# Will this change to a Trainium2 kernel pass its check?

The kernel runs 3 model parts in a row (aimv2, helium, llama1b) on the 8 cores of one Trainium2 chip. It is written with Tile and Bass and kept as a source tree under src/, which a build step joins into one file. The check builds it, runs it in the instruction-level simulator with the race detector on, and compares the outputs with a reference. The source before the change passes.

## The change

~~~diff
--- a/src/aimv2/mlp_up.py
+++ b/src/aimv2/mlp_up.py
@@ -12,10 +12,10 @@
             n = lane.add(lane.engine.tensor_scalar(w[:, i, :], w[:, i, :], g, None, ALU.mult))
         p.at["gained", id(w), i] = n
     lane.over(w)
-def squares(k, p, t):
+def squares(k, p, t, lane):
     x = p.x1R[t]
-    p.at["squared", t] = k.dve.add(k.nc.vector.tensor_tensor(p.sq[t][:], x[:], x[:], ALU.mult))
-    k.dve.over(x, p.sq[t])
+    p.at["squared", t] = lane.add(lane.engine.tensor_tensor(p.sq[t][:], x[:], x[:], ALU.mult))
+    lane.over(x, p.sq[t])
 def products(k, p, t, part):
     nc, i = k.nc, turn_of(t) % 2
     gate, up = k.bank[GATE[i]], k.bank[UP[i]]
--- a/src/aimv2/norm.py
+++ b/src/aimv2/norm.py
@@ -1,32 +1,33 @@
-from src.aimv2.config import EPS, KT, TILES, WIDTH
+from src.aimv2.config import EPS, KT, WIDTH
 from src.common import matmul, norms
 from src.common.arena import wide
 from src.common.types import P
 from src.common.warm import warm
-def run(k, p):
+def pair(k, p, first):
     nc, act, dve, pool, pe = k.nc, k.act, k.dve, k.pool, k.pe
-    squared = [act.add(norms.square_rows(nc, p.h[t][:], p.ssq[t][:], p.x[t][:], WIDTH)) for t in range(TILES)]
-    turned = []
-    def copy_out(lane, copy, t):
-        lane.wait(turned[t])
-        lane.add(copy(p.hT[:, :, t * P : (t + 1) * P], wide(k.bank[t])[:].rearrange("p (k c) -> p k c", k=KT)))
-        lane.over(k.bank[t], p.hT)
-    for t in range(TILES):
-        if t:
-            warm(k, 7, 2)
-        pool.wait(squared[t])
-        n = pool.add(norms.add_eps(nc.gpsimd, p.ssq[t][:], p.ssq[t][:], EPS))
-        pool.wait(n)
-        n = pool.add(norms.inverse_root(k, p.r[t][:], p.ssq[t][:]))
-        pool.over(p.ssq[t])
-        dve.wait(n)
-        n = dve.add(norms.scale_rows(nc, nc.vector, p.h[t][:], p.x[t][:], p.r[t][:]))
-        dve.over(p.x[t], p.r[t])
-        pe.wait(n)
-        out = wide(k.bank[t])[:].rearrange("p (k c) -> p k c", k=KT)
-        turned.append(pe.add(matmul.turn_blocks(nc, out, p.h[t], k.consts.ident, matmul.even_blocks(KT))))
-        pe.over(p.h[t])
-        if t:
-            copy_out(dve, nc.vector.tensor_copy, t - 1)
-    copy_out(act, nc.scalar.copy, TILES - 1)
+    i, tiles = first // 2, (first, first + 1)
+    mean, r = p.ssq[i], p.r[i]
+    a = act.add(norms.square_rows(nc, p.h[first][:], mean[:, 0:1], p.x[first][:], WIDTH))
+    b = dve.add(norms.square_rows_with_eps(nc, p.h[first + 1][:], mean[:, 1:2], p.x[first + 1][:], WIDTH, EPS))
+    dve.wait(a)
+    n = dve.add(norms.add_eps(nc.vector, mean[:, 0:1], mean[:, 0:1], EPS))
+    pool.wait(b, n)
+    n = pool.add(norms.inverse_root(k, r[:], mean[:]))
+    pool.over(mean)
+    dve.wait(n)
+    for j, t in enumerate(tiles):
+        p.at["scaled", t] = dve.add(norms.scale_rows(nc, nc.vector, p.h[t][:], p.x[t][:], r[:, j : j + 1]))
+    dve.over(p.x[first], p.x[first + 1], r)
+def turn(k, p, t, lane):
+    bank = k.bank[t]
+    out = wide(bank)[:].rearrange("p (k c) -> p k c", k=KT)
+    k.pe.wait(p.at["scaled", t])
+    n = k.pe.add(matmul.turn_blocks(k.nc, out, p.h[t], k.consts.ident, matmul.even_blocks(KT)))
+    k.pe.over(p.h[t])
+    warm(k, 7, 1)
+    lane.wait(n)
+    dst = p.hT[:, :, t * P : (t + 1) * P]
+    inst = k.nc.scalar.copy(dst, out) if lane is k.act else k.nc.vector.tensor_copy(dst, out)
+    p.at["turned", t] = lane.add(inst)
+    lane.over(bank, p.hT)
 
--- a/src/aimv2/plan.py
+++ b/src/aimv2/plan.py
@@ -34,8 +34,8 @@
     **per(TILES, "x1s", [P, P], BF16),
     **per(TILES, "ys", [P, P], BF16),
     **per(TILES, "yn", [P, P], BF16),
-    **per(TILES, "ssq", [P, 1], F32),
-    **per(TILES, "r", [P, 1], F32),
+    **per(TILES // 2, "ssq", [P, 2], F32),
+    **per(TILES // 2, "r", [P, 2], F32),
     **per(TILES, "nmax", [P, 1], F32),
     **per(TILES, "rsum", [P, 1], F32),
     **per(TILES, "rinv", [P, 1], F32),
--- a/src/aimv2/qkv.py
+++ b/src/aimv2/qkv.py
@@ -1,16 +1,22 @@
 from src.aimv2.config import KT, SCALE, TILES
 from src.common.types import ACT, ALU, P
 Q, K, V = 4, 5, 6
+def gains(k, p, lane, tiles):
+    for i in tiles:
+        tensor = (p.w1a, p.w1b)[i // 4]
+        w, g = tensor[:, i % 4, :, :], k.consts.gains1[:, i : i + 1]
+        inst = k.nc.scalar.activation(w, w, ACT.Copy, scale=g) if lane is k.act else k.nc.vector.tensor_scalar(w, w, g, None, ALU.mult)
+        p.at["gained", i] = lane.add(inst)
+        lane.over(tensor)
 def products(k, p):
-    nc, dve, pe = k.nc, k.dve, k.pe
+    nc, pe = k.nc, k.pe
     q, kk, v = k.bank[Q], k.bank[K], k.bank[V]
     values = v[:].rearrange("p (t c) -> p t c", t=TILES)
-    k.take(dve, "gains1")
     k.take(pe, Q, K, V)
+    pe.wait(*(p.at["turned", t] for t in range(TILES)))
     for i in range(KT):
         w = (p.w1a, p.w1b)[i // 4][:, i % 4, :, :]
-        n = dve.add(nc.vector.tensor_scalar(w, w, k.consts.gains1[:, i : i + 1], None, ALU.mult))
-        pe.wait(n)
+        pe.wait(p.at["gained", i])
         one = dict(start=i == 0, stop=i == KT - 1)
         p.at["asked"] = pe.add(nc.tensor.matmul(q[:], w[:, 0, :], p.hT[:, i, :], **one))
         p.at["keyed"] = pe.add(nc.tensor.matmul(kk[:], w[:, 1, :], p.hT[:, i, :], **one))
--- a/src/common/norms.py
+++ b/src/common/norms.py
@@ -1,6 +1,8 @@
 from src.common.types import ACT, ALU
 def square_rows(nc, junk, ssq, x, width):
     return nc.scalar.activation(junk, x, ACT.Square, scale=width**-0.5, accum_out=ssq)
+def square_rows_with_eps(nc, junk, mean, x, width, eps):
+    return nc.vector.tensor_tensor_reduce(junk, x, x, 1.0 / width, eps, ALU.mult, ALU.add, mean)
 def add_eps(engine, out, mean, eps):
     return engine.tensor_scalar(out, mean, eps, None, ALU.add)
 def inverse_root(k, r, shifted):
--- a/src/helium/loads.py
+++ b/src/helium/loads.py
@@ -1,13 +1,14 @@
 from src.common.types import P
 from src.helium.config import HEADS
-def load_front(k, b, after):
+def load_front(k, b, half, after):
     ins, loads = k.ins, []
-    for w, first in ((b.wqkv, 0), (b.wtwin, 1024)):
-        for c, n, name in ((0, HEADS * P, "helium_w_q"), (HEADS * P, P, "helium_w_k"), (HEADS * P + P, P, "helium_w_v")):
-            src = ins[name][first : first + 1024, :].rearrange("(k p) c -> p k c", p=P)
-            loads.append((w, w[:, :, c : c + n], src))
-    for raw, name in ((b.cosn, "helium_cos"), (b.sinn, "helium_sin")):
-        loads.append((raw, raw[:], ins[name][:, :].rearrange("(t p) c -> p t c", p=P)))
+    w, first = ((b.wqkv, 0), (b.wtwin, 1024))[half]
+    for c, n, name in ((0, HEADS * P, "helium_w_q"), (HEADS * P, P, "helium_w_k"), (HEADS * P + P, P, "helium_w_v")):
+        src = ins[name][first : first + 1024, :].rearrange("(k p) c -> p k c", p=P)
+        loads.append((w, w[:, :, c : c + n], src))
+    if half:
+        for raw, name in ((b.cosn, "helium_cos"), (b.sinn, "helium_sin")):
+            loads.append((raw, raw[:], ins[name][:, :].rearrange("(t p) c -> p t c", p=P)))
     k.stream.load("load_helium", loads, after=after)
 def load_back(k, b, after):
     src = k.ins["helium_w_o"][:, :].rearrange("(k p) c -> p k c", p=P)
--- a/src/schedule.py
+++ b/src/schedule.py
@@ -41,19 +41,26 @@
             play(k, "aimv2", aimv2(k, a, b, c))
             play(k, "helium", helium(k, a, b, c))
 def enter(k, a, b):
+    act, dve = k.act, k.dve
     return [
         (a_loads.load_entry, a),
         (consts.first,),
         CUT,
-        (warm, 7, 19),
-        (a_norm.run, a),
-        (a_loads.load_rest, a),
-        (h_loads.load_front, b, []),
+        (warm, 7, 8),
         (gains.turn, 7, 1),
         CUT,
+        (warm, 7, 7),
+        (a_norm.pair, a, 0), (a_norm.turn, a, 0, dve), (a_norm.turn, a, 1, act),
+        (a_norm.pair, a, 2),
+        (a_loads.load_rest, a),
+        (h_loads.load_front, b, 0, []),
+        (a_norm.turn, a, 2, act), (a_norm.turn, a, 3, dve),
+        (a_qkv.gains, a, act, range(4)), (a_qkv.gains, a, dve, range(4, 8)),
         (a_qkv.products, a),
-        (a_up.gains, a, k.dve, a.wg, range(8)),
+        (a_up.gains, a, dve, a.wg, range(8)), (a_up.gains, a, act, a.wu, range(4)),
         (a_qkv.copies, a),
+        (a_up.gains, a, dve, a.wu, range(4, 8)),
+        CUT,
         (consts.rest,),
         CUT,
     ]
@@ -63,26 +70,24 @@
     on_dve, on_act = (lambda t: (a_att.copy, a, t, k.dve)), (lambda t: (a_att.copy, a, t, k.act))
     o, o_send = a_project.run, a_project.send
     u, sums, roots, act, turn, down, sq = a_up.products, a_up.sums, a_up.roots, a_up.activate, a_up.turn, a_down.run, a_up.squares
-    gain = lambda lane, *tiles: (a_up.gains, a, lane, a.wu, tiles)
     return [
         (s, a, t1), (s, a, t2), (e, a, t1), (s, a, t3), (e, a, t2), (s, a, t0), (w, a, t1), (e, a, t3),
         on_dve(t1), (m, a, t1), (m_send, a, t1), (w, a, t2), (e, a, t0), on_act(t2), (m, a, t2), (m_send, a, t2),
-        (w, a, t3), on_dve(t3), gain(k.act, 0), (m, a, t3), (m_send, a, t3), (w, a, t0), (o, a, t1), (o_send, a, t1),
-        on_dve(t0), gain(k.act, 1), (m, a, t0), (m_send, a, t0), (o, a, t2), (o_send, a, t2),
-        gain(k.act, 2, 3), gain(k.dve, 4, 5, 6, 7),
-        (sq, a, t1), (u, a, t1, 0), (u, a, t1, 1), (sums, a, t1), (roots, a, t1), (act, a, t1),
+        (w, a, t3), on_dve(t3), (m, a, t3), (m_send, a, t3), (w, a, t0), (o, a, t1), (o_send, a, t1),
+        on_dve(t0), (m, a, t0), (m_send, a, t0), (o, a, t2), (o_send, a, t2),
+        (warm, 4, 4), (sq, a, t1, k.dve), (u, a, t1, 0), (u, a, t1, 1), (sums, a, t1),
         (o, a, t3), (o_send, a, t3), (o, a, t0), (o_send, a, t0),
-        (sq, a, t2), (sums, a, t2), (roots, a, t2),
-        (u, a, t2, 0), (turn, a, t1), (u, a, t2, 1), (act, a, t2), (down, a, t1), (a_down.send, a, t1),
+        (h_loads.load_front, b, 1, [a.x1s[t0]]),
+        (sq, a, t2, k.dve), (roots, a, t1), (act, a, t1), (sq, a, t3, k.pool), (sq, a, t0, k.pool),
+        (u, a, t2, 0), (sums, a, t2), (roots, a, t2), (turn, a, t1), (u, a, t2, 1), (act, a, t2), (down, a, t1), (a_down.send, a, t1),
+        (u, a, t3, 0), (sums, a, t3), (roots, a, t3), (turn, a, t2), (u, a, t3, 1), (act, a, t3), (down, a, t2), (a_down.send, a, t2),
         CUT, (gains.turn, 1, 2), CUT,
+        (a_fold.run, a, t1), (a_fold.send, a, t1), (a_fold.rows, a, t1),
+        (turn, a, t3), (down, a, t3), (a_down.send, a, t3),
         (h_weights.add_up, b, range(4)),
-        (sq, a, t3), (sums, a, t3), (roots, a, t3),
-        (u, a, t3, 0), (turn, a, t2), (u, a, t3, 1), (act, a, t3), (down, a, t2), (a_down.send, a, t2),
-        (a_fold.run, a, t1), (a_fold.send, a, t1), (a_fold.rows, a, t1),
+        (a_fold.run, a, t2), (a_fold.send, a, t2), (a_fold.rows, a, t2),
         (h_weights.add_up, b, range(4, 8)), (h_weights.angles, b),
-        (h_loads.load_back, b, [a.ys[t1]]), (l_loads.load_cache, c, "k", []),
-        (turn, a, t3), (down, a, t3), (a_down.send, a, t3),
-        (a_fold.run, a, t2), (a_fold.send, a, t2), (a_fold.rows, a, t2),
+        (h_loads.load_back, b, [a.ys[t2]]), (l_loads.load_cache, c, "k", []),
     ]
 def helium(k, a, b, c):
     u, act, turn, down, sq, sums, roots = a_up.products, a_up.activate, a_up.turn, a_down.run, a_up.squares, a_up.sums, a_up.roots
@@ -96,9 +101,8 @@
     def mix(t):
         return [(h_att.mix, b, t, 0), (h_att.mix, b, t, 1), (h_att.send, b, t)]
     return [
-        *front(0),
-        (sq, a, t0), (sums, a, t0), (roots, a, t0),
-        (u, a, t0, 0), *rotate(0), (u, a, t0, 1), (act, a, t0),
+        (u, a, t0, 0), (sums, a, t0), (roots, a, t0), (u, a, t0, 1),
+        *front(0), (act, a, t0), *rotate(0),
         (a_fold.run, a, t3), (a_fold.send, a, t3), (a_fold.rows, a, t3),
         (l_loads.load_front, c, [b.qkT]),
         *soften(0), (turn, a, t0), (down, a, t0), (a_down.send, a, t0), *mix(0),
~~~

## Review

This look lists the files of src/: which file holds the lanes?

~~~text
$ wc -l src/*
    1 src/NAME
   51 src/aimv2/attention.py
   11 src/aimv2/config.py
   30 src/aimv2/fold.py
   27 src/aimv2/loads.py
   22 src/aimv2/mlp_down.py
   79 src/aimv2/mlp_up.py
   31 src/aimv2/norm.py
   65 src/aimv2/plan.py
   18 src/aimv2/project.py
   33 src/aimv2/qkv.py
  206 src/build.py
   39 src/common/arena.py
   53 src/common/consts.py
   20 src/common/core.py
   41 src/common/exchange.py
   24 src/common/gains.py
   45 src/common/lanes.py
   15 src/common/matmul.py
   12 src/common/norms.py
   24 src/common/places.py
   21 src/common/play.py
    9 src/common/softmax.py
   18 src/common/stream.py
   11 src/common/types.py
    7 src/common/warm.py
   51 src/helium/attention.py
   12 src/helium/config.py
   14 src/helium/loads.py
   43 src/helium/norm.py
   44 src/helium/plan.py
   27 src/helium/project.py
   49 src/helium/qkv.py
   17 src/helium/weights.py
   22 src/llama1b/cache.py
   12 src/llama1b/config.py
   37 src/llama1b/enter.py
   18 src/llama1b/loads.py
   50 src/llama1b/mix.py
   52 src/llama1b/plan.py
   16 src/llama1b/project.py
   36 src/llama1b/qkv.py
   56 src/llama1b/scores.py
   14 src/main.py
  122 src/schedule.py
 1605 total
~~~

The listing showed src/common/lanes.py with 45 lines. This look reads it whole: how do add, wait and over build the waits between engines, and what does over record?

~~~text
$ cat -n src/common/lanes.py | sed -n '1,45p'
1	from contextlib import contextmanager
2	from dataclasses import dataclass
3	@dataclass(frozen=True)
4	class Mark:
5	    lane: "Lane"
6	    section: int
7	    n: int
8	class Lane:
9	    def __init__(self, tc, engine, name):
10	        self.engine, self.sem = engine, tc.alloc_semaphore(name)
11	        self.n, self.section, self.done = 0, 0, None
12	    def begin(self, section, done):
13	        self.n, self.section, self.done = 0, section, done
14	    def add(self, inst):
15	        inst.then_inc(self.sem, 1)
16	        self.n += 1
17	        return Mark(self, self.section, self.n)
18	    def wait(self, *marks):
19	        for m in marks:
20	            if m is not None and m.section == self.section:
21	                self.engine.wait_ge(m.lane.sem, m.n)
22	    def over(self, *tensors):
23	        self.done.setdefault((self.sem, self.n), []).extend(t[:] for t in tensors)
24	class Lanes:
25	    def __init__(self, tc):
26	        nc = tc.nc
27	        self.tc, self.sections = tc, 0
28	        self.touched = {}
29	        self.pe = Lane(tc, nc.tensor, "pe")
30	        self.act = Lane(tc, nc.scalar, "act")
31	        self.dve = Lane(tc, nc.vector, "dve")
32	        self.pool = Lane(tc, nc.gpsimd, "pool")
33	        self.all = (self.pe, self.act, self.dve, self.pool)
34	    @contextmanager
35	    def section(self, name):
36	        self.sections += 1
37	        self.touched.clear()
38	        done = {}
39	        for lane in self.all:
40	            lane.begin(self.sections, done)
41	        with self.tc.tile_critical(name=name, done=done):
42	            yield
43	            for lane in self.all:
44	                if lane.n:
45	                    lane.over(*self.touched.values())
~~~

lanes.py lines 18 to 21 showed that a wait is emitted when the mark's section equals the lane's, and lines 22 to 23 record done entries per semaphore count. This look reads play.py: how does CUT open sections?

~~~text
$ cat -n src/common/play.py | sed -n '1,21p'
1	CUT = "cut"
2	OUTSIDE = ("send", "store", "load")
3	def play(k, name, steps):
4	    inside, count = [], 0
5	    def flush():
6	        nonlocal count
7	        if inside:
8	            with k.section(f"{name}{count}"):
9	                for fn, *args in inside:
10	                    fn(k, *args)
11	            inside.clear()
12	            count += 1
13	    for step in steps:
14	        if step == CUT:
15	            flush()
16	        elif step[0].__name__.split("__")[-1].startswith(OUTSIDE):
17	            flush()
18	            step[0](k, *step[1:])
19	        else:
20	            inside.append(step)
21	    flush()
~~~

This look reads consts.py: which constants do first and rest write?

~~~text
$ cat -n src/common/consts.py | sed -n '1,53p'
1	from src.common import arena
2	from src.common.types import ALU, BF16, F32, P
3	NEG = -(2.0**100)
4	STAT = (2.0**-8, 2.0**-10, 2.0**-11)
5	PLACES = {
6	    "ident": ([P, P], BF16),
7	    "ones": ([P, P], BF16),
8	    "causal": ([P, P], BF16),
9	    "swap": ([P, P], BF16),
10	    "pick": ([P, 16], BF16),
11	    "own_key": ([64, 16], BF16),
12	    "upper": ([64, P], BF16),
13	    "stat": ([P, 4], BF16),
14	    "zeros": ([P, P], BF16),
15	    "identf": ([P, P], F32),
16	    "blank": ([P, 512], BF16),
17	    "exponent": ([P, 4], F32),
18	    "gains1": ([P, 16], F32),
19	    "gains2": ([P, 32], F32),
20	}
21	class Consts:
22	    def __init__(self, arena_, touched):
23	        self.tensors, self.end = arena_.lay(PLACES, arena.CONSTS, arena.CONSTS_END)
24	        self.touched = touched
25	    def __getattr__(self, name):
26	        tensor = self.__dict__["tensors"][name]
27	        self.touched[name] = tensor
28	        return tensor
29	def first(k):
30	    nc, c = k.nc, k.consts
31	    k.give(k.dve.add(nc.vector.memset(c.blank[:], 0.0)), "blank")
32	    n = k.dve.add(nc.vector.memset(c.ones[:], 1.0))
33	    k.pool.wait(n)
34	    k.pool.add(nc.gpsimd.affine_select(c.ident[:], c.ones[:], [[-1, P]], ALU.is_equal, 0.0, base=0, channel_multiplier=1))
35	    k.pool.add(nc.gpsimd.memset(c.exponent[:], -0.5))
36	def rest(k):
37	    nc, c = k.nc, k.consts
38	    g = nc.gpsimd
39	    k.pool.add(g.memset(c.zeros[:], 0.0))
40	    for i, value in enumerate(STAT):
41	        k.pool.add(g.memset(c.stat[:, i : i + 1], value))
42	    n = k.pool.add(g.tensor_scalar(c.swap[:], c.ones[:], -1.0, None, ALU.mult))
43	    k.pool.wait(n)
44	    k.pool.add(g.affine_select(c.causal[:], c.zeros[:], [[-1, P]], ALU.is_ge, NEG, base=0, channel_multiplier=1))
45	    pairs = c.swap[:].rearrange("p (i s) -> p i s", s=2)
46	    k.pool.add(g.affine_select(pairs[:, :, 0], pairs[:, :, 0], [[-2, 64]], ALU.is_equal, 0.0, base=-1, channel_multiplier=1))
47	    k.pool.add(g.affine_select(pairs[:, :, 1], c.ones[:, 0:64], [[-2, 64]], ALU.is_equal, 0.0, base=0, channel_multiplier=1))
48	    k.pool.add(g.affine_select(c.pick[:], c.ones[:, 0:16], [[-2, 16]], ALU.is_equal, 0.0, base=-1, channel_multiplier=1))
49	    k.pool.add(g.affine_select(c.upper[:], c.ones[0:64, :], [[-1, P]], ALU.is_equal, 0.0, base=64, channel_multiplier=1))
50	    n = k.pool.add(g.affine_select(c.own_key[:], c.zeros[0:64, 0:16], [[-4, 16]], ALU.is_ge, NEG, base=0, channel_multiplier=1))
51	    k.pool.wait(n)
52	    k.pool.add(g.affine_select(c.own_key[:], c.own_key[:], [[4, 16]], ALU.is_ge, NEG, base=3, channel_multiplier=-1))
53	    k.pool.add(g.tensor_copy(c.identf[:], c.ident[:]))
~~~

play.py lines 16 to 20 cut a section at every function whose name starts with load, send or store, so pair 2 and turn 2 fall in different sections and lanes.py line 20 drops the wait. The pair in norm.py does not put h in any over entry, and sections order memory through done. This look asks where the documentation pages speak of tile_critical and done.

~~~text
$ grep -rnE 'tile_critical|done=|done map' docs
(library or docs, not printed)
~~~

The grep in docs pointed to programming-models/02-tile.md, lines 118 to 160, as the section on critical bodies and done. This look reads lines 116 to 180 there: what happens to a tensor that a body writes and done leaves out?

~~~text
$ cat -n docs/trainium-docs/programming-models/02-tile.md | sed -n '116,180p'
(library or docs, not printed)
~~~

By 02-tile.md line 153, in a section with done= a body instruction waits for what came earlier on the tensors it touches, and later code that depends on what the body does with a listed tile waits for that tile's value. By line 160 the drains stay, and a warning comes, when a tensor is unlisted that the context writes or that alloc_sbuf_tensor_at placed (a sem_clear in the body, or a dma_reset there, has the same effect); an access to an unlisted tensor waits for everything before it if the body writes that tensor or it was placed by hand. This look reads core.py: what do take and give add?

~~~text
$ cat -n src/common/core.py | sed -n '1,20p'
1	from src.common.arena import Arena
2	from src.common.consts import Consts
3	from src.common.lanes import Lanes
4	from src.common.stream import Stream
5	class Core(Lanes):
6	    def __init__(self, tc, ins, outs, stack):
7	        super().__init__(tc)
8	        self.nc, self.ins, self.outs = tc.nc, ins, outs
9	        self.arena = Arena(tc.nc, stack)
10	        self.bank = self.arena.bank
11	        self.consts = Consts(self.arena, self.touched)
12	        self.stream = Stream(tc)
13	        self.exchange = None
14	        self.held = {}
15	    def take(self, lane, *names):
16	        lane.wait(*(self.held.get(name) for name in names))
17	    def give(self, mark, *names):
18	        for name in names:
19	            self.held[name] = mark
20	        return mark
~~~

core.py lines 15 to 20 make take a wait for the held mark of a name. This look reads mlp_up.py whole: which lines order squares, gains, products, sums and roots, and which banks do the GATE and UP pairs and the statistics use?

~~~text
$ cat -n src/aimv2/mlp_up.py | sed -n '1,79p'
1	from src.aimv2.config import EPS, GAIN_M, HID, HIDDEN, KT, STAT, turn_of
2	from src.common import matmul, norms
3	from src.common.arena import wide
4	from src.common.types import ACT, ALU, P
5	GATE, UP, TURN = (4, 6), (5, 7), (0, 1)
6	def gains(k, p, lane, w, tiles):
7	    for i in tiles:
8	        g = k.consts.gains1[:, GAIN_M + i : GAIN_M + i + 1]
9	        if lane is k.act:
10	            n = lane.add(k.nc.scalar.activation(w[:, i, :], w[:, i, :], ACT.Copy, scale=g))
11	        else:
12	            n = lane.add(lane.engine.tensor_scalar(w[:, i, :], w[:, i, :], g, None, ALU.mult))
13	        p.at["gained", id(w), i] = n
14	    lane.over(w)
15	def squares(k, p, t):
16	    x = p.x1R[t]
17	    p.at["squared", t] = k.dve.add(k.nc.vector.tensor_tensor(p.sq[t][:], x[:], x[:], ALU.mult))
18	    k.dve.over(x, p.sq[t])
19	def products(k, p, t, part):
20	    nc, i = k.nc, turn_of(t) % 2
21	    gate, up = k.bank[GATE[i]], k.bank[UP[i]]
22	    if part == 0:
23	        k.take(k.pe, GATE[i], UP[i])
24	    for j in range(part * KT // 2, (part + 1) * KT // 2):
25	        one = dict(start=j == 0, stop=j == KT - 1)
26	        k.pe.wait(p.at.get(("gained", id(p.wg), j)), p.at.get(("gained", id(p.wu), j)))
27	        nc.tensor.matmul(gate[:, 0:HIDDEN], p.x1R[t][:, j, :], p.wg[:, j, :], **one)
28	        inst = nc.tensor.matmul(up[:, 0:HIDDEN], p.x1R[t][:, j, :], p.wu[:, j, :], **one)
29	    p.at["multiplied", t] = k.pe.add(inst)
30	    k.pe.over(p.x1R[t], p.wg, p.wu, gate, up)
31	def sums(k, p, t):
32	    number = TURN[turn_of(t) % 2]
33	    bank = k.bank[number]
34	    k.take(k.pe, number)
35	    k.pe.wait(p.at["squared", t])
36	    column = k.consts.stat[:, STAT : STAT + 1]
37	    p.at["summed", t] = k.pe.add(matmul.accumulate(k.nc, bank[:, 0:1], [(p.sq[t][:, j, :], column) for j in range(KT)]))
38	    k.pe.over(p.sq[t], bank)
39	def roots(k, p, t):
40	    nc, number = k.nc, TURN[turn_of(t) % 2]
41	    bank = k.bank[number]
42	    k.dve.wait(p.at["summed", t])
43	    n = k.give(k.dve.add(norms.add_eps(nc.vector, p.mean[t][:], bank[:, 0:1], 4 * EPS)), number)
44	    k.dve.over(bank)
45	    k.pool.wait(n)
46	    n = p.at["rooted", t] = k.pool.add(norms.inverse_root(k, p.rh[t][:], p.mean[t][:]))
47	    k.pool.over(p.mean[t])
48	    k.dve.wait(n)
49	    p.at["halved", t] = k.dve.add(norms.twice_square(nc, p.c[t][:], p.rh[t][:]))
50	    k.dve.over(p.rh[t], p.c[t])
51	def activate(k, p, t):
52	    nc, i = k.nc, turn_of(t) % 2
53	    gate, up = k.bank[GATE[i]], k.bank[UP[i]]
54	    k.take(k.act, ("tanh", i))
55	    k.act.wait(p.at["multiplied", t], p.at["rooted", t])
56	    n = k.act.add(nc.scalar.activation(p.tanh[i][:], gate[:, 0:HIDDEN], ACT.Tanh, scale=p.rh[t][:]))
57	    k.act.over(p.rh[t])
58	    k.take(k.dve, ("gate", i), ("hid", i))
59	    k.dve.wait(n)
60	    n = k.dve.add(nc.vector.scalar_tensor_tensor(p.gate[i][:], p.tanh[i][:], 1.0, gate[:, 0:HIDDEN], ALU.add, ALU.mult))
61	    k.give(n, GATE[i], ("tanh", i))
62	    k.dve.over(gate, p.tanh[i])
63	    k.dve.wait(n, p.at["halved", t])
64	    n = k.dve.add(nc.vector.scalar_tensor_tensor(p.hid[i][:], up[:, 0:HIDDEN], p.c[t][:], p.gate[i][:], ALU.mult, ALU.mult))
65	    p.at["hidden", t] = k.give(n, UP[i], ("gate", i))
66	    k.dve.over(up, p.gate[i], p.c[t], p.hid[i])
67	def turn(k, p, t):
68	    nc, i = k.nc, turn_of(t) % 2
69	    bank = k.bank[TURN[i]]
70	    out = wide(bank)[:, 0 : 3 * P].rearrange("p (j c) -> p j c", j=3)
71	    k.take(k.pe, TURN[i])
72	    k.pe.wait(p.at["hidden", t])
73	    n = k.pe.add(matmul.turn_blocks(nc, out, p.hid[i], k.consts.ident, HID))
74	    k.give(n, ("hid", i))
75	    k.pe.over(p.hid[i])
76	    k.act.wait(n)
77	    k.act.add(nc.scalar.copy(p.hidT[t][:, 0:2, :], out[:, 0:2, :]))
78	    p.at["turned", t] = k.give(k.act.add(nc.scalar.copy(p.hidT[t][0:96, 2, :], out[0:96, 2, :])), TURN[i])
79	    k.act.over(bank, p.hidT[t])
~~~

mlp_up.py lines 5 and 32 use bank 0 or 1 for sums; the new list puts project.run of tile 0 between sums and roots of tile 1. This look reads project.py: does it write column 0 of bank 0 before roots reads it?

~~~text
$ cat -n src/aimv2/project.py | sed -n '1,18p'
1	from src.aimv2.config import KT
2	from src.common import matmul
3	from src.common.types import P
4	def run(k, p, t):
5	    nc, bank = k.nc, k.bank[t]
6	    out = bank[:, 0:P]
7	    k.take(k.pe, t)
8	    matmul.accumulate(nc, out, [(p.wo[:, i, :], p.mixR[t][:, i, :]) for i in range(KT)], stop=False)
9	    n = k.pe.add(nc.tensor.matmul(out, p.xs[:, t, :], k.consts.ident[:], start=False, stop=True))
10	    k.pe.over(p.wo, p.mixR[t], p.xs)
11	    k.dve.wait(n)
12	    n = k.dve.add(nc.vector.tensor_copy(p.x1s[t][:], out))
13	    k.dve.over(p.x1s[t])
14	    k.act.wait(n)
15	    k.give(k.act.add(nc.scalar.copy(p.x1f[t][:], out)), t)
16	    k.act.over(bank, p.x1f[t])
17	def send(k, p, t):
18	    k.exchange.gather(p.x1R[t][:], p.x1s[t][:], "R p c -> S p R c")
~~~

This look reads aimv2/config.py: what is turn_of for tile 1?

~~~text
$ cat -n src/aimv2/config.py | sed -n '1,11p'
1	TOKENS, WIDTH, HEAD, HIDDEN = 512, 1024, 128, 352
2	TILES = TOKENS // 128
3	ORDER = (1, 2, 3, 0)
4	KT = WIDTH // 128
5	EPS = 1e-05
6	SCALE = 0.088388348
7	GAIN_A, GAIN_M = 0, 8
8	HID = ((0, 128), (128, 128), (256, 96))
9	STAT = 0
10	def turn_of(t):
11	    return ORDER.index(t)
~~~

config.py lines 3 and 11 give turn_of 0 for tile 1, so sums of tile 1 fill bank 0, and project.py lines 5 to 9 write bank 0 for tile 0 before roots. The root of a mean that another product has overwritten can be a negative number's. This look reads common/norms.py whole: does inverse_root raise its operand to minus one half?

~~~text
$ cat -n src/common/norms.py | sed -n '1,12p'
1	from src.common.types import ACT, ALU
2	def square_rows(nc, junk, ssq, x, width):
3	    return nc.scalar.activation(junk, x, ACT.Square, scale=width**-0.5, accum_out=ssq)
4	def add_eps(engine, out, mean, eps):
5	    return engine.tensor_scalar(out, mean, eps, None, ALU.add)
6	def inverse_root(k, r, shifted):
7	    exponent = k.consts.exponent[0 : r.shape[0], 0 : r.shape[1]]
8	    return k.nc.gpsimd.tensor_tensor(r, shifted, exponent, ALU.pow)
9	def twice_square(nc, out, r):
10	    return nc.vector.scalar_tensor_tensor(out, r, 2.0, r, ALU.mult, ALU.mult)
11	def scale_rows(nc, engine, out, x, r):
12	    return engine.tensor_scalar(out, x, r, None, ALU.mult)
~~~

The exact start flag of project.py line 8 depends on matmul.accumulate. This look reads common/matmul.py whole: is start True by default, so that column 0 of bank 0 is replaced and not added to?

~~~text
$ cat -n src/common/matmul.py | sed -n '1,15p'
1	from src.common.types import P
2	def accumulate(nc, out, pairs, start=True, stop=True):
3	    pairs = list(pairs)
4	    inst = None
5	    for i, (lhsT, rhs) in enumerate(pairs):
6	        inst = nc.tensor.matmul(out, lhsT, rhs, start=start and i == 0, stop=stop and i == len(pairs) - 1)
7	    return inst
8	def turn_blocks(nc, out, src, ident, widths):
9	    inst = None
10	    rows = src.shape[0]
11	    for j, (first, w) in enumerate(widths):
12	        inst = nc.tensor.transpose(out[0:w, j, :], src[:, first : first + w], ident[0:rows, 0:rows])
13	    return inst
14	def even_blocks(n):
15	    return [(j * P, P) for j in range(n)]
~~~

matmul.py line 2 sets start True by default. The rule for pow on negative numbers stays open. Does the check report NaN from roots of tile 1?

## Verdict

1. The change moves roots and activate of tile 1 behind project.run of tiles 3 and 0; sums of tile 1 stays ahead.
2. config.py lines 3 and 11 give turn_of(1) = 0, so sums (mlp_up.py lines 5, 32 to 37) fills column 0 of bank 0. project.py lines 5 to 9 use bank t, so tile 0 writes columns 0 to 127 of bank 0, with start=True (matmul.py line 2).
3. Before, roots read bank 0 and gave it (mlp_up.py line 43) before project.run(0) took it. Now that mark does not exist yet; every access is ordered, but the value is replaced.
4. roots(1) reads signed residual features of tile 0 as its mean. norms.py line 8 raises them to -0.5; a negative base likely gives NaN, which activate carries into the hidden rows of tile 1. No printed page states the rule for pow.
5. Norm: pair(2) leaves h2 and h3 out of done; 02-tile.md line 160 keeps drains with a warning, so ordering holds.
6. wg and wu are listed on both sides (mlp_up.py lines 14, 30).
7. Open: the pool's wait for x1R, the load of wtwin. Step 4 weighs most.

Forecast: NaN or inf.

## The check

~~~text
tile_stack_aimv2_helium_llama1b.py: 43 modules, 1457 lines
E   concourse.bass_interp.WorkerFailure: Worker process crashed during simulation: 3 (exit code 1), 4 (exit code 1), 5 (exit code 1), 6 (exit code 1), 7 (exit code 1), 8 (exit code 1)
E   Worker 3 raised bass_rust.NonfiniteError: timed_kernel/a_rh1_188 has 57 nan elements, 44.53125%
E   caused by RuntimeError: in instruction I-898: OpDebugInfo(OpDebugInfoData { op_name: None, tensorizer_id: None, filename: Some("tile_stack_aimv2_helium_llama1b.py"), lineno: Some(434), bass_funcname: Some("common_norms__twice_square"), kernel_name: Some("test_tile_stack_aimv2_helium_llama1b:timed_kernel"), 
E   (The other workers' errors are in this exception's `raised`, and on stderr.)
1 failed
~~~

## Finding the cause

The run raised NonfiniteError for a_rh1 with 57 NaN elements, 44.5 percent, in twice_square, which agrees with roots of tile 1 reading replaced values in bank 0. This look reads schedule.py in its changed form: on which lines do sums, project.run and roots of tile 1 stand?

~~~text
$ cat -n src/schedule.py | sed -n '43,112p'
43	def enter(k, a, b):
44	    act, dve = k.act, k.dve
45	    return [
46	        (a_loads.load_entry, a),
47	        (consts.first,),
48	        CUT,
49	        (warm, 7, 8),
50	        (gains.turn, 7, 1),
51	        CUT,
52	        (warm, 7, 7),
53	        (a_norm.pair, a, 0), (a_norm.turn, a, 0, dve), (a_norm.turn, a, 1, act),
54	        (a_norm.pair, a, 2),
55	        (a_loads.load_rest, a),
56	        (h_loads.load_front, b, 0, []),
57	        (a_norm.turn, a, 2, act), (a_norm.turn, a, 3, dve),
58	        (a_qkv.gains, a, act, range(4)), (a_qkv.gains, a, dve, range(4, 8)),
59	        (a_qkv.products, a),
60	        (a_up.gains, a, dve, a.wg, range(8)), (a_up.gains, a, act, a.wu, range(4)),
61	        (a_qkv.copies, a),
62	        (a_up.gains, a, dve, a.wu, range(4, 8)),
63	        CUT,
64	        (consts.rest,),
65	        CUT,
66	    ]
67	def aimv2(k, a, b, c):
68	    t1, t2, t3, t0 = 1, 2, 3, 0
69	    s, e, w, m, m_send = a_att.scores, a_att.exponents, a_att.weights, a_att.mix, a_att.send
70	    on_dve, on_act = (lambda t: (a_att.copy, a, t, k.dve)), (lambda t: (a_att.copy, a, t, k.act))
71	    o, o_send = a_project.run, a_project.send
72	    u, sums, roots, act, turn, down, sq = a_up.products, a_up.sums, a_up.roots, a_up.activate, a_up.turn, a_down.run, a_up.squares
73	    return [
74	        (s, a, t1), (s, a, t2), (e, a, t1), (s, a, t3), (e, a, t2), (s, a, t0), (w, a, t1), (e, a, t3),
75	        on_dve(t1), (m, a, t1), (m_send, a, t1), (w, a, t2), (e, a, t0), on_act(t2), (m, a, t2), (m_send, a, t2),
76	        (w, a, t3), on_dve(t3), (m, a, t3), (m_send, a, t3), (w, a, t0), (o, a, t1), (o_send, a, t1),
77	        on_dve(t0), (m, a, t0), (m_send, a, t0), (o, a, t2), (o_send, a, t2),
78	        (warm, 4, 4), (sq, a, t1, k.dve), (u, a, t1, 0), (u, a, t1, 1), (sums, a, t1),
79	        (o, a, t3), (o_send, a, t3), (o, a, t0), (o_send, a, t0),
80	        (h_loads.load_front, b, 1, [a.x1s[t0]]),
81	        (sq, a, t2, k.dve), (roots, a, t1), (act, a, t1), (sq, a, t3, k.pool), (sq, a, t0, k.pool),
82	        (u, a, t2, 0), (sums, a, t2), (roots, a, t2), (turn, a, t1), (u, a, t2, 1), (act, a, t2), (down, a, t1), (a_down.send, a, t1),
83	        (u, a, t3, 0), (sums, a, t3), (roots, a, t3), (turn, a, t2), (u, a, t3, 1), (act, a, t3), (down, a, t2), (a_down.send, a, t2),
84	        CUT, (gains.turn, 1, 2), CUT,
85	        (a_fold.run, a, t1), (a_fold.send, a, t1), (a_fold.rows, a, t1),
86	        (turn, a, t3), (down, a, t3), (a_down.send, a, t3),
87	        (h_weights.add_up, b, range(4)),
88	        (a_fold.run, a, t2), (a_fold.send, a, t2), (a_fold.rows, a, t2),
89	        (h_weights.add_up, b, range(4, 8)), (h_weights.angles, b),
90	        (h_loads.load_back, b, [a.ys[t2]]), (l_loads.load_cache, c, "k", []),
91	    ]
92	def helium(k, a, b, c):
93	    u, act, turn, down, sq, sums, roots = a_up.products, a_up.activate, a_up.turn, a_down.run, a_up.squares, a_up.sums, a_up.roots
94	    t0, t3 = 0, 3
95	    def front(t):
96	        return [(h_qkv.products, a, b, t), (h_norm.squares, a, b, t), (h_norm.sums, b, t), (h_norm.roots, b, t)]
97	    def rotate(t):
98	        return [(h_qkv.swap, b, t), (h_norm.tables, b, t), (h_qkv.values, b, t), (h_qkv.rotate, b, t), (h_project.own_columns, a, b, t)]
99	    def soften(t):
100	        return [(h_att.scores, b, t, 0), (h_att.scores, b, t, 1), (h_att.weights, b, t, 0), (h_att.weights, b, t, 1)]
101	    def mix(t):
102	        return [(h_att.mix, b, t, 0), (h_att.mix, b, t, 1), (h_att.send, b, t)]
103	    return [
104	        (u, a, t0, 0), (sums, a, t0), (roots, a, t0), (u, a, t0, 1),
105	        *front(0), (act, a, t0), *rotate(0),
106	        (a_fold.run, a, t3), (a_fold.send, a, t3), (a_fold.rows, a, t3),
107	        (l_loads.load_front, c, [b.qkT]),
108	        *soften(0), (turn, a, t0), (down, a, t0), (a_down.send, a, t0), *mix(0),
109	        *front(1), (l_qkv.tables, c), *rotate(1),
110	        (l_loads.load_cache, c, "v", [b.mixs[0]]), (l_loads.load_back, c, []),
111	        *l_cache.steps(k, c)[:2], *soften(1), *l_cache.steps(k, c)[2:],
112	        (h_project.run, b, 0), (l_enter.pick, b, c), (l_enter.send, c), *mix(1),
~~~

The crash names a_rh1 and workers 3 to 8. This look searches check.log for errors and warnings: does it name another tile, race, drain or refused step beside the NaN in rh1?

~~~text
$ grep -rnE 'a_rh|NonfiniteError|Race|uninitialized|potentially conflicting|drain|deadlock|raised' check.log
1:WARNING: tile_critical section (traced at src/common/lanes.py:41) still waits and drains, because done= leaves out timed_kernel/a_h2_116, timed_kernel/a_h3_117
34:bass_rust.NonfiniteError: timed_kernel/a_rh1_188 has 69 nan elements, 53.90625%
52:bass_rust.NonfiniteError: timed_kernel/a_rh1_188 has 57 nan elements, 44.53125%
70:bass_rust.NonfiniteError: timed_kernel/a_rh1_188 has 70 nan elements, 54.6875%
88:bass_rust.NonfiniteError: timed_kernel/a_rh1_188 has 75 nan elements, 58.59375%
106:bass_rust.NonfiniteError: timed_kernel/a_rh1_188 has 63 nan elements, 49.21875%
124:bass_rust.NonfiniteError: timed_kernel/a_rh1_188 has 65 nan elements, 50.78125%
139:E   Worker 3 raised bass_rust.NonfiniteError: timed_kernel/a_rh1_188 has 57 nan elements, 44.53125%
141:E   (The other workers' errors are in this exception's `raised`, and on stderr.)
143:WARNING  concourse:_compat.py:1116 tile_critical section (traced at src/common/lanes.py:41) still waits and drains, because done= leaves out timed_kernel/a_h2_116, timed_kernel/a_h3_117
~~~

check.log names a_rh1 alone in its NaN lines, with 57 to 75 NaN elements, and warns that h2 and h3 are left out of done; schedule.py lines 78 to 81 put project.run of tile 0 between sums and roots of tile 1. Does moving sums behind it remove the NaN?

NonfiniteError names a_rh1 with 57 of 128 elements NaN. Line 78 of the changed schedule.py runs sums of tile 1, which puts its mean into column 0 of bank 0 (turn_of(1) is 0, mlp_up.py TURN). Line 79 runs project.run of tile 0, which takes bank 0 (project.py lines 5 and 7) and overwrites columns 0 to 127 with start=True. Line 81 then runs roots of tile 1, which adds eps to column 0 of bank 0, now signed residual features, and inverse_root raises them to -0.5; negative ones give NaN, about half. Nothing races: the accesses are ordered, but bank 0 was given again before its reader. The line that set it off is the move of roots behind the two project.run steps, while sums stayed ahead of them.

~~~diff
--- a/src/schedule.py
+++ b/src/schedule.py
@@ -75,10 +75,10 @@
         on_dve(t1), (m, a, t1), (m_send, a, t1), (w, a, t2), (e, a, t0), on_act(t2), (m, a, t2), (m_send, a, t2),
         (w, a, t3), on_dve(t3), (m, a, t3), (m_send, a, t3), (w, a, t0), (o, a, t1), (o_send, a, t1),
         on_dve(t0), (m, a, t0), (m_send, a, t0), (o, a, t2), (o_send, a, t2),
-        (warm, 4, 4), (sq, a, t1, k.dve), (u, a, t1, 0), (u, a, t1, 1), (sums, a, t1),
+        (warm, 4, 4), (sq, a, t1, k.dve), (u, a, t1, 0), (u, a, t1, 1),
         (o, a, t3), (o_send, a, t3), (o, a, t0), (o_send, a, t0),
         (h_loads.load_front, b, 1, [a.x1s[t0]]),
-        (sq, a, t2, k.dve), (roots, a, t1), (act, a, t1), (sq, a, t3, k.pool), (sq, a, t0, k.pool),
+        (sq, a, t2, k.dve), (sums, a, t1), (roots, a, t1), (act, a, t1), (sq, a, t3, k.pool), (sq, a, t0, k.pool),
         (u, a, t2, 0), (sums, a, t2), (roots, a, t2), (turn, a, t1), (u, a, t2, 1), (act, a, t2), (down, a, t1), (a_down.send, a, t1),
         (u, a, t3, 0), (sums, a, t3), (roots, a, t3), (turn, a, t2), (u, a, t3, 1), (act, a, t3), (down, a, t2), (a_down.send, a, t2),
         CUT, (gains.turn, 1, 2), CUT,
~~~

The kernel should pass: sums of tile 1 writes bank 0 after the copies of project.run of tile 0, and roots reads it at once, so rh1 should be finite. The drain warning for h2 and h3 should stay and likely costs only time.

~~~text
tile_stack_aimv2_helium_llama1b.py: 43 modules, 1457 lines
Relative error of output 0 in the simulator: 4.038e-03
Relative error of output 1 in the simulator: 6.257e-03
Relative error of output 2 in the simulator: 7.531e-03
1 passed
~~~

The fix was run again with one part left out at a time (lines of the changed kernel):
- src/schedule.py:78: not needed, the check passes without it.
- src/schedule.py:81: needed, the last part left.

What is left of the fix, which passes:

~~~diff
--- a/src/schedule.py
+++ b/src/schedule.py
@@ -78,7 +78,7 @@
         (warm, 4, 4), (sq, a, t1, k.dve), (u, a, t1, 0), (u, a, t1, 1), (sums, a, t1),
         (o, a, t3), (o_send, a, t3), (o, a, t0), (o_send, a, t0),
         (h_loads.load_front, b, 1, [a.x1s[t0]]),
-        (sq, a, t2, k.dve), (roots, a, t1), (act, a, t1), (sq, a, t3, k.pool), (sq, a, t0, k.pool),
+        (sq, a, t2, k.dve), (sums, a, t1), (roots, a, t1), (act, a, t1), (sq, a, t3, k.pool), (sq, a, t0, k.pool),
         (u, a, t2, 0), (sums, a, t2), (roots, a, t2), (turn, a, t1), (u, a, t2, 1), (act, a, t2), (down, a, t1), (a_down.send, a, t1),
         (u, a, t3, 0), (sums, a, t3), (roots, a, t3), (turn, a, t2), (u, a, t3, 1), (act, a, t3), (down, a, t2), (a_down.send, a, t2),
         CUT, (gains.turn, 1, 2), CUT,
~~~

## Why

In src/schedule.py the change kept sums of tile 1 (line 78) ahead of project.run of tile 0 (line 79) but moved roots of tile 1 behind it, to line 81. Sums of tile 1 and project.run of tile 0 both write bank 0: turn_of(1) is 0 in config.py, and project.py uses bank t. The projection replaced the mean in column 0, so roots took signed values to the power -0.5, and the run stopped on NaN in a_rh1. Adding sums of tile 1 again on line 81, right before roots, was enough to pass, even with the earlier one kept.

In these runs, roots of tile 1 failed where project.run of tile 0 came between it and the last sums of tile 1, and held where nothing wrote bank 0 between those two.

Read before the verdict: src/common/lanes.py:1-45, src/common/play.py:1-21, src/common/consts.py:1-53, docs/trainium-docs/programming-models/02-tile.md:116-180, src/common/core.py:1-20, src/aimv2/mlp_up.py:1-79, src/aimv2/project.py:1-18, src/aimv2/config.py:1-11, src/common/norms.py:1-12, src/common/matmul.py:1-15.
